# Will this change to a Trainium2 kernel pass its check?

The kernel runs 3 model parts in a row (unet, mamba780, pythia1b) on the 8 cores of one Trainium2 chip. It is written with Tile and Bass and kept as a source tree under src/, which a build step joins into one file. The check builds it, runs it in the instruction-level simulator with the race detector on, and compares the outputs with a reference. The source before the change passes.

## The change

~~~diff
--- a/src/common/stream.py
+++ b/src/common/stream.py
@@ -13,10 +13,9 @@
     for dst, src in parts:
         queue.dma_start(out=dst, in_=src).then_inc(k.small[slot], 16)
     done[(k.small[slot], 16 * len(parts))] = [tensor[:]]
-def vectors(k, name, loads, more=(0, [])):
+def vectors(k, name, loads):
     done = {}
     with k.tc.tile_critical(name=name, done=done):
-        issue(k, done, more)
         for slot, tensor, parts in loads:
             together(k, done, slot, tensor, parts, k.nc.sync)
 def start(k, x, first, weights):
--- a/src/loads.py
+++ b/src/loads.py
@@ -19,31 +19,27 @@
     return 0, [(k.s.xt, k.s.xt[:], k.i["unet_x"][:, :].rearrange("(a p) c -> p a c", p=128))]
 def first(k):
     return 1, taps(k.s.wc1, k.i["unet_w_c1"])
-def second(k):
-    return 4, attention(k, "q", 0, 256)[0:1] + attention(k, "k", 128, 320)[0:1]
 def conv0(k):
-    return 6, taps(k.s.wc2, k.i["unet_w_c2"]) + attention(k, "q", 0, 256)[1:] + attention(k, "k", 128, 320)[1:] + attention(k, "v", 384, 512)[0:1]
+    return 4, taps(k.s.wc2, k.i["unet_w_c2"]) + attention(k, "q", 0, 256) + attention(k, "k", 128, 320) + attention(k, "v", 384, 512)[0:1]
 def conv1(k):
     s, out = k.s, k.i["unet_w_o"]
     by_head = out[0:1024, :].rearrange("(r h p) n -> h p r n", h=2, p=64)
     return 12, (attention(k, "v", 384, 512)[1:] + [(s.wos, s.wos[:], out[1024:1280, :].rearrange("(i p) n -> p i n", p=64)), (s.wo0, s.wo0[:], by_head[0]), (s.wo1, s.wo1[:], by_head[1])]
-                + by_chunk(k.s.pq, k.i["pythia1b_w_q"][:, :], 2))
+                + cache(s.kn, k.i["pythia1b_k_past"]) + by_chunk(s.pq, k.i["pythia1b_w_q"][:, :], 2))
 def qkv(k):
     s, i = k.s, k.i
     u, half = i["mamba780_w_u"], [(0, 5), (5, 10)]
     low = u[:, k.low()]
-    return 2, (repeated(s.wdt, i["mamba780_w_dt"][:, :], [(0, 10)]) + repeated(s.wu, k.own(u[:, :], 384), half)
+    return 5, (repeated(s.wdt, i["mamba780_w_dt"][:, :], [(0, 10)]) + repeated(s.wu, k.own(u[:, :], 384), half)
                + [(s.wdb, s.wdb[:, 0:10, 96:128], rows(low[0:1280], 10)), (s.wdb, s.wdb[:, 10:12, 96:128], rows(low[1280:1536], 2))])
 def scores(k):
     s, i = k.s, k.i
-    return 8, repeated(s.wz, i["mamba780_w_z"][:, :], [(0, 5), (5, 10)])
-def keys(k):
-    return 11, cache(k.s.kn, k.i["pythia1b_k_past"])
+    return 12, repeated(s.wz, i["mamba780_w_z"][:, :], [(0, 5), (5, 10)])
 def project(k):
-    return 6, by_chunk(k.s.wmo, k.i["mamba780_w_o"][:, :], 3) + by_chunk(k.s.pup, k.i["pythia1b_w_up"][:, :], 8)
+    return 15, by_chunk(k.s.wmo, k.i["mamba780_w_o"][:, :], 3) + by_chunk(k.s.pup, k.i["pythia1b_w_up"][:, :], 8)
 def tail(k):
-    return 1, cache(k.s.val, k.i["pythia1b_v_past"]) + by_chunk(k.s.po, k.i["pythia1b_w_o"][:, :], 2)
+    return 10, cache(k.s.val, k.i["pythia1b_v_past"]) + by_chunk(k.s.po, k.i["pythia1b_w_o"][:, :], 2)
 def mix(k):
     i = k.i
-    return 6, by_chunk(k.s.pk, i["pythia1b_w_k"][:, :], 2) + by_chunk(k.s.pv, i["pythia1b_w_v"][:, :], 2) + by_chunk(k.s.pdown, k.i["pythia1b_w_down"][:, :], 8)
+    return 15, by_chunk(k.s.pk, i["pythia1b_w_k"][:, :], 2) + by_chunk(k.s.pv, i["pythia1b_w_v"][:, :], 2) + by_chunk(k.s.pdown, k.i["pythia1b_w_down"][:, :], 8)
 
--- a/src/pythia/cache.py
+++ b/src/pythia/cache.py
@@ -1,16 +1,16 @@
 def turn_keys(k, first, last, banks):
     nc, s = k.nc, k.s
-    n = last - first
-    done = {(k.pe, n): [s.kn[:], s.ident[:]], (k.act, n - n // 2): [s.kt[:], *k.whole(banks[0])], (k.dve, n // 2): [s.kt[:], *k.whole(banks[1])]}
+    n, ring = last - first, len(banks)
+    done = {(k.pe, n): [s.kn[:], s.ident[:]], (k.act, n - n // 2): [s.kt[:], *k.whole(*banks[0::2])], (k.dve, n // 2): [s.kt[:], *k.whole(*banks[1::2])]}
     with k.tc.tile_critical(name=f"pythia_keys{first}", done=done):
         for i in range(n):
-            g = first + i
-            if i >= 2:
-                nc.tensor.wait_ge(k.dve if i % 2 else k.act, i // 2)
+            g, bank = first + i, banks[i % ring]
+            if i >= ring:
+                nc.tensor.wait_ge(k.dve if i % 2 else k.act, (i - ring) // 2 + 1)
             for q in range(4):
-                m = nc.tensor.matmul(k.bank(banks[i % 2], 128, 128, 128 * q), lhsT=s.kn[:, 2 * g + q // 2, 128 * (q % 2) : 128 * (q % 2) + 128], rhs=s.ident[:], start=True, stop=True)
+                m = nc.tensor.matmul(k.bank(bank, 128, 128, 128 * q), lhsT=s.kn[:, 2 * g + q // 2, 128 * (q % 2) : 128 * (q % 2) + 128], rhs=s.ident[:], start=True, stop=True)
             m.then_inc(k.pe, 1)
-            src = k.bank(banks[i % 2]).rearrange("p (q e s) -> p e q s", q=2, e=2)
+            src = k.bank(bank).rearrange("p (q e s) -> p e q s", q=2, e=2)
             if i % 2:
                 nc.vector.wait_ge(k.pe, i + 1)
                 nc.vector.tensor_copy(s.kt[:, :, 2 * g : 2 * g + 2, :], src).then_inc(k.dve, 1)
--- a/src/pythia/plan.py
+++ b/src/pythia/plan.py
@@ -5,7 +5,7 @@
     ("pk", "w_pythia", 8192, (128, 16, 256), BF),
     ("pv", "w_pythia", 16384, (128, 16, 256), BF),
     ("pup", "w_pythia", 24576, (128, 16, 1024), BF),
-    ("kn", "w_unet", 18432, (128, 24, 256), BF),
+    ("kn", "w_pythia", 24576, (128, 24, 256), BF),
     ("po", "w_pythia", 57344, (128, 2, 2048), BF),
     ("kt", "w_pythia", 65536, (128, 2, 24, 128), BF),
     ("val", "w_mamba", 18432, (128, 24, 256), BF),
--- a/src/schedule.py
+++ b/src/schedule.py
@@ -13,7 +13,7 @@
     consts.first(k)
     consts.second(k)
     k.read_index()
-    stream.vectors(k, "unet_biases", vectors.heads(k), loads.second(k))
+    stream.vectors(k, "unet_biases", vectors.heads(k))
     u_in.intake(k)
     conv.first(k, loads.conv0(k), consts.third)
     stream.vectors(k, "mamba_vectors", vectors.mamba(k))
@@ -21,14 +21,14 @@
     conv.second(k, loads.conv1(k))
     stream.vectors(k, "pythia_vectors", vectors.pythia(k))
     u_qkv.project(k, loads.qkv(k))
-    u_at.attend(k, loads.scores(k), loads.keys(k))
+    u_at.attend(k, loads.scores(k))
     vectors.turn_mamba(k)
     steps.prepare(k)
     vectors.turn_pythia(k)
     m_in.prepare(k)
     proj.output(k)
     m_pr.taps(k)
-    cache.turn_keys(k, 0, 6, (6, 7))
+    cache.turn_keys(k, 0, 12, (4, 5, 6, 7))
 def mamba(k):
     proj.send_rows(k)
     m_pr.project(k, loads.project(k))
@@ -42,7 +42,6 @@
     p_in.norm(k)
     gates.gate(k, 2)
     gates.grams(k)
-    cache.turn_keys(k, 6, 12, (6, 7))
     ssd.mix(k, loads.mix(k))
     heads.heads(k)
     k.nc.sync.dma_start(out=k.o[0][:, :], in_=k.y0d[:, 0:1280])
--- a/src/unet/attention.py
+++ b/src/unet/attention.py
@@ -86,7 +86,7 @@
         v.wait_ge(k.pe, BACK[h])
         v.tensor_scalar(hd.mix[h][:], k.bank(BANKP[h], 64), head(s, "bv_own")[64 * h : 64 * h + 64], None, OP.add).then_inc(k.dve, 1)
     maxima("s", 0, 1), maxima(0, 0, 1, 2, 3), maxima(1, 0, 1), norm("s"), maxima(1, 2, 3), norm(0), copy(0), norm(1), copy(1)
-def attend(k, loads, behind):
+def attend(k, loads):
     s = k.s
     hd = Heads(s)
     with exchange.opened(k, [s.mixs_all[:], s.mix0_all[:], s.mix1_all[:]], 3) as cc:
@@ -95,7 +95,6 @@
                 (k.dve, 15): [s.mix0[:]], (k.dve, 18): [s.mix1[:], *every, *k.whole(0, 2, 4, 5, 6, 7)]}
         with k.tc.tile_critical(name="unet_attention", done=done):
             stream.issue(k, done, loads, [(k.pe, 3)])
-            stream.issue(k, done, behind, [(k.pe, 16)])
             tensor_engine(k, hd)
             scalar_engine(k, hd)
             vector_engine(k, hd)
~~~

## Review

The diff moves tile kn from w_unet 18432 to w_pythia 24576, the offset that the diff also prints for pup, and loads it from conv1 instead of behind attention. Which tiles does src/ place in w_pythia, w_unet and w_mamba, at which offsets and shapes, so that the neighbours of the new kn range can be worked out?

~~~text
$ grep -rnE '"w_(pythia|unet|mamba)"' src
src/mamba/plan.py:3:    ("wz", "w_mamba", 0, (128, 12, 384), BF),
src/mamba/plan.py:4:    ("wmo", "w_mamba", 9216, (128, 24, 192), BF),
src/mamba/plan.py:5:    ("wu", "w_mamba", 18432, (128, 12, 384), BF),
src/mamba/plan.py:6:    ("wdt", "w_mamba", 33024, (128, 12, 6), BF),
src/mamba/plan.py:7:    ("wdb", "w_mamba", 33184, (128, 12, 128), BF),
src/mamba/plan.py:11:    ("mgall2", "w_mamba", 0, (128, 8, 384), BF),
src/mamba/plan.py:13:    ("sel5", "w_unet", 15616, (26, 5, 128), BF),
src/mamba/plan.py:15:    ("bcall", "w_unet", 4096, (32, 8, 384), BF),
src/pythia/plan.py:3:    ("pdown", "w_unet", 0, (128, 8, 2048), BF),
src/pythia/plan.py:4:    ("pq", "w_pythia", 0, (128, 16, 256), BF),
src/pythia/plan.py:5:    ("pk", "w_pythia", 8192, (128, 16, 256), BF),
src/pythia/plan.py:6:    ("pv", "w_pythia", 16384, (128, 16, 256), BF),
src/pythia/plan.py:7:    ("pup", "w_pythia", 24576, (128, 16, 1024), BF),
src/pythia/plan.py:8:    ("kn", "w_unet", 18432, (128, 24, 256), BF),
src/pythia/plan.py:9:    ("po", "w_pythia", 57344, (128, 2, 2048), BF),
src/pythia/plan.py:10:    ("kt", "w_pythia", 65536, (128, 2, 24, 128), BF),
src/pythia/plan.py:11:    ("val", "w_mamba", 18432, (128, 24, 256), BF),
src/pythia/plan.py:15:    ("hwa", "w_mamba", 33184, (128, 16, 24), F32),
src/pythia/plan.py:16:    ("ha", "w_mamba", 34720, (128, 16, 24), BF),
src/pythia/plan.py:17:    ("hwm", "w_unet", 32768, (128, 16, 24), F32),
src/pythia/plan.py:20:    ("qkv", "w_mamba", 30720, (128, 6, 24), F32),
src/pythia/plan.py:21:    ("qb", "w_mamba", 31296, (128, 2, 24), BF),
src/pythia/plan.py:22:    ("rtmp", "w_mamba", 31392, (128, 2, 24), F32),
src/pythia/plan.py:23:    ("prod", "w_mamba", 31584, (128, 2, 24), F32),
src/pythia/plan.py:24:    ("st", "w_mamba", 31776, (128, 24), F32),
src/pythia/plan.py:25:    ("pex", "w_mamba", 31872, (24, 129), F32),
src/pythia/plan.py:26:    ("pp", "w_mamba", 32416, (24, 130), BF),
src/pythia/plan.py:27:    ("sm", "w_mamba", 32704, (24, 4), F32),
src/pythia/plan.py:28:    ("ptk", "w_mamba", 32736, (128, 24), BF),
src/pythia/plan.py:29:    ("dg", "w_mamba", 32800, (24, 24), BF),
src/pythia/plan.py:30:    ("mixf", "w_mamba", 32864, (128, 2, 24), F32),
src/pythia/plan.py:31:    ("mixk", "w_mamba", 33056, (128, 2, 24), BF),
src/pythia/plan.py:32:    ("hid", "w_mamba", 33152, (128, 8, 24), BF),
src/pythia/plan.py:33:    ("up", "w_pythia", 0, (128, 8, 24), F32),
src/pythia/plan.py:34:    ("part", "w_pythia", 768, (128, 384), F32),
src/pythia/plan.py:35:    ("parts8", "w_pythia", 2304, (128, 8, 48), F32),
src/pythia/plan.py:36:    ("fsum", "w_pythia", 3840, (128, 48), F32),
src/pythia/plan.py:37:    ("xb", "w_pythia", 4064, (24, 256), F32),
src/pythia/plan.py:38:    ("bsl", "w_pythia", 5088, (24, 2, 256), BF),
src/pythia/plan.py:39:    ("xsl", "w_pythia", 6112, (24, 256), BF),
(67 lines in all)
~~~

The diff places kn at w_pythia 24576 with 24*256*2 = 12288 bytes, so 24576 to 36864, inside pup; the listing, from before the change, still has it at w_unet 18432; 27 further lines were cut off. The cut lines likely name src/unet, since mamba and pythia were shown. Which tiles of src/unet lie in w_pythia, and do any share bytes 24576 to 36864?

~~~text
$ grep -rnE '"w_(pythia|unet|mamba)"' src/unet
src/unet/plan.py:3:    ("wc1", "w_unet", 0, (128, 3, 10, 160), BF),
src/unet/plan.py:4:    ("wc2", "w_unet", 9600, (128, 3, 10, 160), BF),
src/unet/plan.py:5:    ("wqkv", "w_unet", 19200, (128, 10, 576), BF),
src/unet/plan.py:6:    ("wo0", "w_unet", 30720, (64, 8, 160), BF),
src/unet/plan.py:8:    ("wos", "w_unet", 33280, (64, 4, 160), BF),
src/unet/plan.py:11:    ("mix0_all", "w_unet", 4096, (64, 8, 512), BF),
src/unet/plan.py:34:    ("y0b", "w_unet", 12288, (32, 512), BF),
src/unet/plan.py:35:    ("y0tok", "w_unet", 13312, (128, 4, 160), BF),
src/unet/plan.py:36:    ("y0a", "w_unet", 14592, (128, 512), BF),
src/unet/plan.py:39:    ("mixtok0", "w_unet", 0, (128, 4, 64), BF),
src/unet/plan.py:40:    ("mixtok1", "w_unet", 512, (128, 4, 64), BF),
src/unet/plan.py:41:    ("mixtoks", "w_unet", 1024, (128, 2, 64), BF),
src/unet/plan.py:42:    ("mix0", "w_unet", 1280, (64, 512), BF),
src/unet/plan.py:43:    ("mix1", "w_unet", 2304, (64, 512), BF),
src/unet/plan.py:44:    ("mixs", "w_unet", 3328, (64, 256), BF),
~~~

None of the 15 lines of src/unet lies in w_pythia, so kn at 24576 meets no tile of that list; pup shares its first 12288 bytes, and 12 cut lines stay unread. From the schedule hunk: in which order do conv1, turn_keys, m_pr.project and the later users stand in src/schedule.py, and which work now stands between the kn reads and the pup load?

~~~text
$ cat -n src/schedule.py | sed -n '1,60p'
1	from src import last, loads
2	from src.common import consts, stream, vectors
3	from src.mamba import gates, intake as m_in, output as m_out, project as m_pr, ssd, steps, tail as m_tail
4	from src.pythia import cache, heads, intake as p_in, output as p_out
5	from src.unet import attention as u_at, conv, intake as u_in, proj, qkv as u_qkv
6	def run(k):
7	    with k.tc.manual_schedule():
8	        unet(k)
9	        mamba(k)
10	        pythia(k)
11	def unet(k):
12	    stream.start(k, loads.start(k), vectors.residues(k), loads.first(k))
13	    consts.first(k)
14	    consts.second(k)
15	    k.read_index()
16	    stream.vectors(k, "unet_biases", vectors.heads(k), loads.second(k))
17	    u_in.intake(k)
18	    conv.first(k, loads.conv0(k), consts.third)
19	    stream.vectors(k, "mamba_vectors", vectors.mamba(k))
20	    vectors.turn_heads(k)
21	    conv.second(k, loads.conv1(k))
22	    stream.vectors(k, "pythia_vectors", vectors.pythia(k))
23	    u_qkv.project(k, loads.qkv(k))
24	    u_at.attend(k, loads.scores(k), loads.keys(k))
25	    vectors.turn_mamba(k)
26	    steps.prepare(k)
27	    vectors.turn_pythia(k)
28	    m_in.prepare(k)
29	    proj.output(k)
30	    m_pr.taps(k)
31	    cache.turn_keys(k, 0, 6, (6, 7))
32	def mamba(k):
33	    proj.send_rows(k)
34	    m_pr.project(k, loads.project(k))
35	    m_in.local_moves(k)
36	    m_tail.tail(k, loads.tail(k))
37	    m_out.send_tail(k)
38	    gates.gate(k, 0)
39	    p_in.receive(k, m_out.tail)
40	    gates.gate(k, 1)
41	def pythia(k):
42	    p_in.norm(k)
43	    gates.gate(k, 2)
44	    gates.grams(k)
45	    cache.turn_keys(k, 6, 12, (6, 7))
46	    ssd.mix(k, loads.mix(k))
47	    heads.heads(k)
48	    k.nc.sync.dma_start(out=k.o[0][:, :], in_=k.y0d[:, 0:1280])
49	    p_in.residual(k)
50	    p_out.down(k)
51	    m_out.scales(k)
52	    last.last(k)
~~~

src/schedule.py:29-34 shows proj.output, m_pr.taps, turn_keys, proj.send_rows and m_pr.project in that order, so the kn reads stand one block or more before the pup load. From the changed hunk of stream.py and the altered integers in loads.py: what does that first integer select, which queue do the loads use, and what waits does issue place before each?

~~~text
$ cat -n src/common/stream.py | sed -n '1,50p'
1	SLOTS = 16
2	DEPTH = 3
3	def issue(k, done, loads, gate=()):
4	    first, units = loads
5	    for sem, value in gate:
6	        k.nc.sync.wait_ge(sem, value)
7	    for n, (tensor, dst, src) in enumerate(units):
8	        if n >= DEPTH:
9	            k.nc.sync.wait_ge(k.ring[(first + n - DEPTH) % SLOTS], 16)
10	        k.nc.sync.dma_start(out=dst, in_=src).then_inc(k.ring[(first + n) % SLOTS], 16)
11	        done[(k.ring[(first + n) % SLOTS], 16)] = [tensor[:]]
12	def together(k, done, slot, tensor, parts, queue):
13	    for dst, src in parts:
14	        queue.dma_start(out=dst, in_=src).then_inc(k.small[slot], 16)
15	    done[(k.small[slot], 16 * len(parts))] = [tensor[:]]
16	def vectors(k, name, loads, more=(0, [])):
17	    done = {}
18	    with k.tc.tile_critical(name=name, done=done):
19	        issue(k, done, more)
20	        for slot, tensor, parts in loads:
21	            together(k, done, slot, tensor, parts, k.nc.sync)
22	def start(k, x, first, weights):
23	    done = {}
24	    with k.tc.tile_critical(name="first_loads", done=done):
25	        issue(k, done, x)
26	        for slot, tensor, parts in first:
27	            together(k, done, slot, tensor, parts, k.nc.scalar)
28	        issue(k, done, weights, [(k.small[slot], 16 * len(parts))])
~~~

src/common/stream.py:1-11 shows the integer is the first of 16 ring slots, loads run on nc.sync, and from the fourth unit on the queue waits for slot first+n-3 to reach 16. How many units does each function of src/loads.py return, so that the slot each block takes before and after the change can be counted?

~~~text
$ cat -n src/loads.py | sed -n '1,52p'
1	def rows(src, c):
2	    return src.rearrange("(p c) n -> p c n", c=c)
3	def taps(w, src):
4	    return [(w, w[:, j], rows(src[j], 10)) for j in (1, 0, 2)]
5	def attention(k, n, own, sh):
6	    src, w = k.i["unet_w_" + n], k.s.wqkv
7	    return [(w, w[:, :, own : own + 128], rows(k.own(src[:, :], 128), 10)), (w, w[:, :, sh : sh + 64], rows(k.shared(src[:, :]), 10))]
8	def repeated(w, src, cuts):
9	    main = rows(src[0:1280], 10)
10	    return [(w, w[:, lo:hi, :], main[:, lo:hi, :]) for lo, hi in cuts] + [(w, w[:, 10:12, :], rows(src[1280:1536], 2))]
11	def by_chunk(w, src, n):
12	    chunks = src.rearrange("(c p) n -> p c n", p=128)
13	    step = chunks.shape[1] // n
14	    return [(w, w[:, step * i : step * i + step, :], chunks[:, step * i : step * i + step, :]) for i in range(n)]
15	def cache(w, src):
16	    by_position = src[:, 0].rearrange("b s e -> s b e")
17	    return [(w, w[:, b : b + 8, :], by_position[:, b : b + 8, :]) for b in (0, 8, 16)]
18	def start(k):
19	    return 0, [(k.s.xt, k.s.xt[:], k.i["unet_x"][:, :].rearrange("(a p) c -> p a c", p=128))]
20	def first(k):
21	    return 1, taps(k.s.wc1, k.i["unet_w_c1"])
22	def second(k):
23	    return 4, attention(k, "q", 0, 256)[0:1] + attention(k, "k", 128, 320)[0:1]
24	def conv0(k):
25	    return 6, taps(k.s.wc2, k.i["unet_w_c2"]) + attention(k, "q", 0, 256)[1:] + attention(k, "k", 128, 320)[1:] + attention(k, "v", 384, 512)[0:1]
26	def conv1(k):
27	    s, out = k.s, k.i["unet_w_o"]
28	    by_head = out[0:1024, :].rearrange("(r h p) n -> h p r n", h=2, p=64)
29	    return 12, (attention(k, "v", 384, 512)[1:] + [(s.wos, s.wos[:], out[1024:1280, :].rearrange("(i p) n -> p i n", p=64)), (s.wo0, s.wo0[:], by_head[0]), (s.wo1, s.wo1[:], by_head[1])]
30	                + by_chunk(k.s.pq, k.i["pythia1b_w_q"][:, :], 2))
31	def qkv(k):
32	    s, i = k.s, k.i
33	    u, half = i["mamba780_w_u"], [(0, 5), (5, 10)]
34	    low = u[:, k.low()]
35	    return 2, (repeated(s.wdt, i["mamba780_w_dt"][:, :], [(0, 10)]) + repeated(s.wu, k.own(u[:, :], 384), half)
36	               + [(s.wdb, s.wdb[:, 0:10, 96:128], rows(low[0:1280], 10)), (s.wdb, s.wdb[:, 10:12, 96:128], rows(low[1280:1536], 2))])
37	def scores(k):
38	    s, i = k.s, k.i
39	    return 8, repeated(s.wz, i["mamba780_w_z"][:, :], [(0, 5), (5, 10)])
40	def keys(k):
41	    return 11, cache(k.s.kn, k.i["pythia1b_k_past"])
42	def project(k):
43	    return 6, by_chunk(k.s.wmo, k.i["mamba780_w_o"][:, :], 3) + by_chunk(k.s.pup, k.i["pythia1b_w_up"][:, :], 8)
44	def tail(k):
45	    return 1, cache(k.s.val, k.i["pythia1b_v_past"]) + by_chunk(k.s.po, k.i["pythia1b_w_o"][:, :], 2)
46	def mix(k):
47	    i = k.i
48	    return 6, by_chunk(k.s.pk, i["pythia1b_w_k"][:, :], 2) + by_chunk(k.s.pv, i["pythia1b_w_v"][:, :], 2) + by_chunk(k.s.pdown, k.i["pythia1b_w_down"][:, :], 8)
~~~

Counted from src/loads.py with the diff applied: conv0 has 3+2+2+1 = 8 units on slots 4-11, conv1 1+3+3+2 = 9 on 12-15 and 0-4, qkv 2+3+2 = 7 on 5-11, scores 3 on 12-14, project 11 from 15, tail 5 from 10. Open: the pup overwrite of kn, ring resets between blocks, banks 4-5. Where does src/ issue loads with which gate, and where are ring, bank and whole defined?

~~~text
$ grep -rnE 'stream\.issue|k\.ring|ring =|\.ring|def (bank|whole|low)|tile_critical\(|sem_clear|clear' src
src/mamba/gates.py:7:    with k.tc.tile_critical(name=f"mamba_gate{n}", done=done):
src/mamba/gates.py:17:    with k.tc.tile_critical(name="mamba_grams", done={(k.pe, 1): [s.bcall[:]], (k.act, 1): [s.gt[:], *k.whole(0)], (k.act, 2): [s.spare[:], s.mhalf[:]]}):
src/mamba/output.py:12:    with k.tc.tile_critical(name="mamba_tail_out", done=done):
src/mamba/output.py:26:    with k.tc.tile_critical(name="mamba_scales", done=done):
src/mamba/output.py:39:    with k.tc.tile_critical(name=f"mamba_out{tt}", done=done):
src/mamba/tail.py:12:    with k.tc.tile_critical(name="mamba_tail", done=done):
src/mamba/tail.py:13:        stream.issue(k, done, loads)
src/mamba/project.py:96:        with k.tc.tile_critical(name="mamba_project", done=done):
src/mamba/project.py:97:            stream.issue(k, done, loads, [(k.dve, 10)])
src/mamba/ssd.py:74:        with k.tc.tile_critical(name="mamba_mix", done=done):
src/mamba/ssd.py:75:            stream.issue(k, done, loads)
src/pythia/intake.py:18:    with k.tc.tile_critical(name="pythia_norm", done=done):
src/pythia/intake.py:50:    with k.tc.tile_critical(name="pythia_residual", done={(k.dve, 2): [s.xb[:], s.bsl[:], s.xsl[:]]}):
src/pythia/output.py:9:        with k.tc.tile_critical(name="pythia_down", done=done):
src/pythia/output.py:26:    with k.tc.tile_critical(name="pythia_sum", done=done):
src/pythia/cache.py:5:    with k.tc.tile_critical(name=f"pythia_keys{first}", done=done):
src/pythia/heads.py:90:    with k.tc.tile_critical(name="pythia_heads", done=done):
src/common/kit.py:7:        self.ring = [tc.alloc_semaphore(f"load{n}") for n in range(16)]
src/common/kit.py:15:    def bank(self, b, rows=128, cols=512, at=0):
src/common/kit.py:18:    def whole(self, *numbers):
src/common/kit.py:23:    def low(self):
src/common/arena.py:28:def banks(nc):
src/common/stream.py:9:            k.nc.sync.wait_ge(k.ring[(first + n - DEPTH) % SLOTS], 16)
src/common/stream.py:10:        k.nc.sync.dma_start(out=dst, in_=src).then_inc(k.ring[(first + n) % SLOTS], 16)
src/common/stream.py:11:        done[(k.ring[(first + n) % SLOTS], 16)] = [tensor[:]]
src/common/stream.py:18:    with k.tc.tile_critical(name=name, done=done):
src/common/stream.py:24:    with k.tc.tile_critical(name="first_loads", done=done):
src/unet/proj.py:14:        with k.tc.tile_critical(name="unet_proj", done=done):
src/unet/intake.py:23:        with k.tc.tile_critical(name="unet_intake", done=done):
src/unet/conv.py:51:        with k.tc.tile_critical(name=f"unet_conv{which}", done=done):
src/unet/conv.py:52:            stream.issue(k, done, loads, [(k.pe, 3)])
src/unet/attention.py:96:        with k.tc.tile_critical(name="unet_attention", done=done):
src/unet/attention.py:97:            stream.issue(k, done, loads, [(k.pe, 3)])
src/unet/attention.py:98:            stream.issue(k, done, behind, [(k.pe, 16)])
src/unet/qkv.py:14:    with k.tc.tile_critical(name="unet_qkv", done=done):
src/unet/qkv.py:15:        stream.issue(k, done, loads, [(k.pe, 1)])
~~~

The grep shows the gates: conv (k.pe, 3), qkv (k.pe, 1), attention (k.pe, 3) and (k.pe, 16), mamba_project (k.dve, 10), tail and mamba_mix none; it shows no clear in src/, and bank and whole stand in kit.py:15-22 unread. From src/mamba/project.py:96-97, where pup is loaded: what does the done map name, and which PSUM banks does project name?

~~~text
$ cat -n src/mamba/project.py | sed -n '50,110p'
50	    conv(1)
51	    for n in range(3):
52	        for i, c in enumerate(ORDER):
53	            m = t.matmul(k.bank(5, 128, TAIL, TAIL * n), lhsT=s.wz[:, c, 128 * n : 128 * n + 128], rhs=s.xg[:, c, CUT:T], start=i == 0, stop=i == CHUNKS - 1)
54	    m.then_inc(k.pe, 1)
55	    t.wait_ge(k.act, 13)
56	    conv(2)
57	def vector_engine(k):
58	    s, v = k.s, k.nc.vector
59	    intake.gains(k)
60	    intake.root(k, pe=17, dve=12)
61	    v.wait_ge(k.act, 13)
62	    v.tensor_mul(s.ub[LOW, UH : UH + T], k.bank(6, 128, T)[LOW], s.rbc[LOW]).then_inc(k.dve, 1)
63	    v.tensor_mul(s.rem[:], k.bank(6, 96, T), s.rbc[0:96]).then_inc(k.dve, 1)
64	    for n in range(3):
65	        v.wait_ge(k.pe, READY[n])
66	        v.tensor_mul(s.u[:, n, UH : UH + T], k.bank(BANK[n], 128, T), s.rbc[:]).then_inc(k.dve, 1)
67	    steps.running_sum(k, act=14, dve=18)
68	    v.wait_ge(k.pe, 23)
69	    v.tensor_tensor(s.gate24[:], k.bank(5, 128, 3 * TAIL).rearrange("p (n t) -> p n t", n=3), s.rbc[:, CUT:T].unsqueeze(1).broadcast_to([128, 3, TAIL]), OP.mult).then_inc(k.dve, 1)
70	def scalar_engine(k):
71	    s, a = k.s, k.nc.scalar
72	    def silu(n):
73	        a.wait_ge(k.pe, DONE[n])
74	        a.activation(s.act3[:, n, :], k.bank(CONV[n], 128, T), FN.Silu).then_inc(k.act, 1)
75	    ahead(k, FN.Softplus)
76	    intake.squares(k)
77	    a.wait_ge(k.pe, 19)
78	    a.copy(s.rbc[:], k.bank(3, 128, T)).then_inc(k.act, 1)
79	    steps.positive(k, dve=15)
80	    ahead(k, FN.Silu, 1)
81	    a.wait_ge(k.pe, 20)
82	    a.activation(s.bcl[:], k.bank(1, 32, T), FN.Silu).then_inc(k.act, 1)
83	    silu(0), silu(1)
84	    a.wait_ge(k.dve, 26)
85	    a.activation(s.gate24[:], s.gate24[:], FN.Silu).then_inc(k.act, 1)
86	    silu(2)
87	    ahead(k, FN.Exp, 2).then_inc(k.act, 1)
88	def project(k, loads):
89	    s = k.s
90	    x = [getattr(s, f"xf{n}")[:] for n in range(5)]
91	    with exchange.opened(k, [s.bcall[:]], 1) as cc:
92	        done = {(k.pe, 24): [*x, s.sel5[:], s.wu[:], s.wz[:], s.wdb[:], s.dtap[:], s.btap[:], s.ones[:], s.identf[:], s.u[:], s.ub[:], s.sq[:], s.rt[:], s.xg[:], *k.whole(*range(8))],
93	                (k.act, 15): [s.bcl[:]], (k.act, 20): [*x, s.spare[:], s.act3[:], s.gate24[:], s.dtv[:], s.sq[:], s.rbc[:], s.dtc[:], s.mhalf[:], *k.whole(0, 2, 7)],
94	                (k.dve, 26): [*x, s.xg[:], s.gamf[:], s.u[:], s.ub[:], s.rem[:], s.run[:], s.parts[:], s.hi[:], s.rt[:], s.rbc[:], s.gate24[:], s.ones96[:], s.dtc[:], *k.whole(0, 4, 5, 6, 7)],
95	                (k.pool, 1): [s.rt[:], s.mhalf[:]]}
96	        with k.tc.tile_critical(name="mamba_project", done=done):
97	            stream.issue(k, done, loads, [(k.dve, 10)])
98	            tensor_engine(k)
99	            vector_engine(k)
100	            scalar_engine(k)
101	        exchange.gather(k, cc, [(s.bcall[:], s.bcl[:], "R p f -> S p R f", None)])
~~~

The lines show pup is issued after (k.dve, 10), and the project done map names no kn or kt, so the order of kn before pup is sought in turn_keys and at block entry. Lines 53-82 use banks 1, 3, 5 and 6 by number, and line 92 lists all eight. In which file and lines of the libraries does it stand how Tile's critical section orders accesses with earlier blocks and resets its semaphores?

~~~text
$ grep -rnE 'def tile_critical|tile_critical|\bdone\b.*(sem|wait|critical)|manual_schedule' lib/concourse
(library or docs, not printed)
~~~

The grep pointed to tile_rust.pyi at line 849 for the definition and to integration.py for examples that use it. Reading the definition from there: which accesses does a section with a done map wait for at entry, on which engines, and are tiles of one arena with overlapping bytes, such as kn and pup, treated as conflicting; when are ring semaphores reset to zero?

~~~text
$ cat -n lib/concourse/tile_rust.pyi | sed -n '845,924p'
(library or docs, not printed)
~~~

Those stub lines give only the signature; they do not show entry waits, overlap or resets, so these stay open. The changed turn_keys depends on them for banks 4-5, kn and its counts of 12, 6 and 6. What do the pages in docs/ say that a critical section with a done map waits for, whether per byte range, and when it resets semaphores?

~~~text
$ grep -rnE 'done=|done map|`done`|tile_critical.*(wait|entry|clear|reset|overlap|section)' docs
(library or docs, not printed)
~~~

The grep pointed to programming-models/02-tile.md: lines 118-160 describe sections, with lines 147-160 on the done map, counts from entry and left-out tensors; the printed lines were cut. What is ordered by the map, who waits at entry, and what happens to overlapping tiles such as kn and pup that a map lists or leaves out?

~~~text
$ cat -n docs/trainium-docs/programming-models/02-tile.md | sed -n '116,166p'
(library or docs, not printed)
~~~

Lines 147-157 of 02-tile.md answer it: with a done map, body instructions wait for earlier work on their tensors, work after the section that depends on how it used a tile in the map waits for the value listed for that tile, tensors that alloc_sbuf_tensor_at placed on shared bytes under different names are aliases and, except among the instructions within one body, are ordered like overlapping accesses to one tensor, and the map's values count from the section's entry. turn_keys lists kn at (k.pe, 12), which orders pup. From schedule.py:29-33, do proj.output and send_rows hold or read banks 4-5 around turn_keys, and what does that map list?

~~~text
$ cat -n src/unet/proj.py | sed -n '1,60p'
1	from src.common import exchange
2	from src.common.types import OP
3	from src.common.vectors import UNET
4	from src.unet.config import T
5	def output(k):
6	    nc, s = k.nc, k.s
7	    t, v, a = nc.tensor, nc.vector, nc.scalar
8	    steps = [(s.wos[:, i, :], s.mixs_all[:].rearrange("p r f -> p (r f)")[:, i * T : i * T + T]) for i in range(4)]
9	    steps += [(w[:, r, :], mix[:, r, :]) for w, mix in ((s.wo0, s.mix0_all), (s.wo1, s.mix1_all)) for r in range(8)]
10	    xf = [getattr(s, f"xf{n}") for n in range(5)]
11	    with exchange.opened(k, [p[:] for p in xf], 5) as cc:
12	        done = {(k.pe, 2): [s.wos[:], s.wo0[:], s.wo1[:], s.mixs_all[:], s.mix0_all[:], s.mix1_all[:]], (k.pe, 5): [s.qsel[:], s.pb[:], s.ident[:]],
13	                (k.dve, 1): [s.y0a[:]], (k.dve, 2): [s.y0b[:], s.x1a[:], s.x1b[:], s.uvec[:], *k.whole(0, 2)], (k.act, 3): [s.y0tok[:], s.pb[:], *k.whole(2, 4, 5)]}
14	        with k.tc.tile_critical(name="unet_proj", done=done):
15	            for lo, hi in ((0, 4), (4, 12), (12, 20)):
16	                for n in range(lo, hi):
17	                    m = t.matmul(k.bank(2)[32 * (n % 4) : 32 * (n % 4) + 32], lhsT=steps[n][0][:, 4:160:5], rhs=steps[n][1], start=n < 4, stop=n >= 16)
18	                if hi == 20:
19	                    m.then_inc(k.pe, 1)
20	                for n in range(lo, hi):
21	                    for q in range(4):
22	                        m = t.matmul(k.bank(0)[32 * q : 32 * q + 32], lhsT=steps[n][0][:, q:160:5], rhs=steps[n][1], start=n == 0, stop=n == 19)
23	            m.then_inc(k.pe, 1)
24	            a.wait_ge(k.pe, 1)
25	            a.copy(s.pb[:], k.bank(2)).then_inc(k.act, 1)
26	            t.wait_ge(k.act, 1)
27	            t.matmul(k.bank(1, 32), lhsT=s.qsel[:], rhs=s.pb[:], start=True, stop=True).then_inc(k.pe, 1)
28	            for tile, (y, x1, ps) in enumerate(((s.y0a, s.x1a, k.bank(0)), (s.y0b, s.x1b, k.bank(1, 32)))):
29	                v.wait_ge(k.pe, 2 + tile)
30	                v.scalar_tensor_tensor(y[:], ps, s.uvec[0 : ps.shape[0], UNET.index("b_o"), tile : tile + 1], x1[:], OP.add, OP.add).then_inc(k.dve, 1)
31	            t.wait_ge(k.dve, 1)
32	            for g in range(4):
33	                m = t.matmul(k.bank(4, 128, 128, g * 128), lhsT=s.y0a[:, g * 128 : g * 128 + 128], rhs=s.ident[:], start=True, stop=True)
34	            m.then_inc(k.pe, 1)
35	            t.wait_ge(k.dve, 2)
36	            for g in range(4):
37	                m = t.matmul(k.bank(5, 128, 32, 32 * g), lhsT=s.y0b[:, g * 128 : g * 128 + 128], rhs=s.ident[0:32, 0:32], start=True, stop=True)
38	            m.then_inc(k.pe, 1)
39	            tok = s.y0tok[:].rearrange("p g (m r) -> p g r m", r=5)
40	            a.wait_ge(k.pe, 4)
41	            for g in range(4):
42	                m = a.copy(tok[:, g, 0:4, :], k.bank(4, 128, 128, g * 128).rearrange("p (r m) -> p r m", r=4))
43	            m.then_inc(k.act, 1)
44	            a.wait_ge(k.pe, 5)
45	            a.copy(tok[:, :, 4, :], k.bank(5, 128, 128).rearrange("p (g m) -> p g m", g=4)).then_inc(k.act, 1)
46	        exchange.gather(k, cc, exchange.channels(xf, s.y0a, s.y0b, 384))
47	def send_rows(k):
48	    rows = k.y0d[:, 0:1280].rearrange("(a p) c -> p a c", p=128)
49	    with exchange.opened(k, [rows], 1, stream="rows") as cc:
50	        exchange.gather(k, cc, [(rows, k.s.y0tok[:], "R p a c -> S p a (R c)", None)])
~~~

proj.py:12-45 answers it: banks 4 and 5 are read by the scalar copies at lines 42 and 45 and listed at (k.act, 3), and send_rows at 47-50 sends y0tok and names no bank. Still open are the 12 cut placement lines and the unread conv body. Does the changed kernel pass with kn at w_pythia 24576, four-bank turning and the new slots?

## Verdict

1. The change moves kn to w_pythia 24576, loads it in conv1, turns all 12 groups before mamba and renumbers ring slots.
2. Bytes: kn takes 24*256*2 = 12288, so 24576-36864, inside pup, clear of pv below and po at 57344. pup loads in mamba_project (project.py:96-97), after turn_keys (schedule.py:31-34). turn_keys lists kn at (k.pe, 12); 02-tile.md:153-154 orders aliases at section edges, so pup waits. This risk weighs most and closes.
3. Banks 4-5: proj.py:42 and 45 read them, line 13 lists them at (k.act, 3). send_rows (47-50) reads y0tok. mamba_project's writes to banks 4-7 follow turn_keys' listed act and dve values.
4. Bank ring: for i >= 4 the wait (i-4)//2+1 is the copy of group i-4: i=4 gives 1, i=11 gives 4, which is group 7. Counts 12, 6, 6 match.
5. Slots: conv0 8 from 4, conv1 9 from 12, qkv 7 from 5, scores 3 from 12, project 11 from 15, tail 5 from 10, mix 12 from 15. None repeats within a section. By 02-tile.md:157, Tile keeps count of a listed semaphore up to the close of the context and raises the body's own wait_ge on it by what had been counted when the section began; an increment made on this core is held back while the preceding section still has some of its count to make.
6. Queue: stream.py:8-9 waits for earlier loads.
7. Open: kt's second half is now written before norm and gates; the 12 cut placement lines could share it. Likely harmless. The conv body is unread; its gate is unchanged.

Forecast: passes.

## The check

~~~text
tile_stack_unet_mamba780_pythia1b.py: 36 modules, 1562 lines
Relative error of output 0 in the simulator: 3.061e-03
Relative error of output 1 in the simulator: 4.607e-03
Relative error of output 2 in the simulator: 5.397e-03
1 passed
~~~

## What the pass rests on

The check answers that the changed kernel passes, with relative errors 3.061e-03, 4.607e-03 and 5.397e-03. The order of kn before pup may have a second guard, since the last vector copy of turn_keys waits for (k.pe, 12) ahead of the (k.dve, 10) gate. The new bank wait has no second guard in the hunk. Does lowering it by one copy make the check fail?

With four banks, the tensor engine reaches bank 4 again at group 4 and must wait for the first scalar copy, and reaches bank 5 again at group 5 and must wait for the first vector copy. The value (i - ring) // 2 + 1 is exactly the copy of group i - 4. Without the added one, groups 4 and 5 wait for zero copies and each later group for one copy too few, so the matmuls write a bank whose copy to kt may still be reading. The race detector should report a data race on those PSUM banks.

~~~diff
--- a/src/pythia/cache.py
+++ b/src/pythia/cache.py
@@ -6,7 +6,7 @@
         for i in range(n):
             g, bank = first + i, banks[i % ring]
             if i >= ring:
-                nc.tensor.wait_ge(k.dve if i % 2 else k.act, (i - ring) // 2 + 1)
+                nc.tensor.wait_ge(k.dve if i % 2 else k.act, (i - ring) // 2)
             for q in range(4):
                 m = nc.tensor.matmul(k.bank(bank, 128, 128, 128 * q), lhsT=s.kn[:, 2 * g + q // 2, 128 * (q % 2) : 128 * (q % 2) + 128], rhs=s.ident[:], start=True, stop=True)
             m.then_inc(k.pe, 1)
~~~

Data race: the build should succeed, and the race detector likely stops the run with a RaceCondition between a matmul of pythia_keys0 writing a bank in 4-7 and the copy of the group four earlier.

~~~text
tile_stack_unet_mamba780_pythia1b.py: 36 modules, 1562 lines
E   concourse.bass_interp.WorkerRaceCondition: Worker process crashed during simulation: 1 (exit code 1), 2 (exit code 1), 3 (exit code 1), 4 (exit code 1), 5 (exit code 1), 6 (exit code 1), 7 (exit code 1), 8 (exit code 1)
E   Worker 1 raised bass_rust.PsumBankConflict: PSUM bank conflict (core 0): PE WRITE(bank4) and the earlier Activation READ(bank4) both use PSUM bank 4, partitions 0-31, and nothing orders them: the earlier instruction is Activation instruction #53 and engine PE is only synchronized with Activation instructions through #52. Two engines may not access one 2048-byte PSUM bank within the same 32-partition quadrant at the same time, reads included and whether or not their bytes overlap (here partitions 0-127 on Activation and 0-127 on PE): the bank is one single-ported RAM per partition and the hardware does not arbitrate. On trn2 the NEFF runs to completion and NRT reports TRAINIUM_NC_ERROR_TYPE_PSUM_COLLISION (NRT_EXEC_COMPLETED_WITH_ERR, code 1004), a colliding read can return corrupted data and a colliding Activation or DVE write is mostly dropped; measured for every pairing of a PE write, an Activation read or write and a DVE read or write in one block, clean across quadrants and across banks. Order the two with a semaphore wait, or put them on different banks. (neuron-cc's schedul
E   Prior Instruction I-1667 : ACT TensorCopy wait:S[PE_88]>=12 out=[dt.bfloat16@timed_kernel/kt_247_set:[[6144, 128], [3072, 2], [1, 256]]] in=[dt.float32@bank4_set:[[512, 128], [128, 2], [256, 2], [1, 128]]]  update:S[act]++1 layer=timed_kernel
E   Current Instruction I-1687 :  PE Matmult wait:S[act]>=36 out=[dt.float32@bank4_set:[[512, 128], [1, 128]]] in=[dt.bfloat16@timed_kernel/ident_94_set:[[128, 128], [1, 128]], dt.bfloat16@timed_kernel/kn_245_set+2048:[[6144, 128], [1, 128]]] start_tensor_calc=True stop_tensor_calc=True tile_size=(128, 128) tile_position=(0, 0)  layer=timed_kernel
E   Prior READ AP: PhysicalAccessPattern(ap=[[512, 128], [128, 2], [256, 2], [1, 128]], offset=0, dtype=dt.float32, dynamic_ap_info=None, memref='bank4', memsetref='bank4_set', shape_register=None, bass_ap=None)
E   Current WRITE AP: PhysicalAccessPattern(ap=[[512, 128], [1, 128]], offset=0, dtype=dt.float32, dynamic_ap_info=None, memref='bank4', memsetref='bank4_set', shape_register=None, bass_ap=None)
E   Prior Instruction Traceback:
E     File "test_sim_stack_unet_mamba780_pythia1b.py", line 1161, in test_tile_stack_unet_mamba780_pythia1b
E       _rtest()
E     File "test_sim_stack_unet_mamba780_pythia1b.py", line 867, in test_tile_stack_unet_mamba780_pythia1b
E       _ret = tile_stack_unet_mamba780_pythia1b_kernel(tc, ins, outs)
E     File "src/main.py:27, in tile_stack_unet_mamba780_pythia1b_kernel
E       schedule__run(k)
E     File "src/schedule.py:8, in schedule__run
E       schedule__unet(k)
E     File "src/schedule.py:31, in schedule__unet
E       pythia_cache__turn_keys(k, 0, 12, (4, 5, 6, 7))
E     File "src/pythia/cache.py:19, in pythia_cache__turn_keys
E       nc.scalar.copy(s.kt[:, :, 2 * g : 2 * g + 2, :], src).then_inc(k.act, 1)
E   Current Instruction Traceback:
E     File "test_sim_stack_unet_mamba780_pythia1b.py", line 1161, in test_tile_stack_unet_mamba780_pythia1b
E       _rtest()
E     File "test_sim_stack_unet_mamba780_pythia1b.py", line 867, in test_tile_stack_unet_mamba780_pythia1b
E       _ret = tile_stack_unet_mamba780_pythia1b_kernel(tc, ins, outs)
E     File "src/main.py:27, in tile_stack_unet_mamba780_pythia1b_kernel
E       schedule__run(k)
E     File "src/schedule.py:8, in schedule__run
E       schedule__unet(k)
E     File "src/schedule.py:31, in schedule__unet
E       pythia_cache__turn_keys(k, 0, 12, (4, 5, 6, 7))
E     File "src/pythia/cache.py:11, in pythia_cache__turn_keys
E       m = nc.tensor.matmul(k.bank(bank, 128, 128, 128 * q), lhsT=s.kn[:, 2 * g + q // 2, 128 * (q % 2) : 128 * (q % 2) + 128], rhs=s.ident[:], start=True, stop=True)
E   (The other workers' errors are in this exception's `raised`, and on stderr.)
1 failed
~~~

## Why

In src/pythia/cache.py, turn_keys now cycles through banks 4 to 7. From group 4 on, the tensor engine waits on k.act or k.dve for (i - ring) // 2 + 1 copies, the last being that of group i - 4, and the check passed. With one copy fewer the run failed: worker 1 raised PsumBankConflict on bank 4, between a matmul's write at cache.py:11 and the scalar engine's earlier read at cache.py:19, with nothing ordering them. The runs do not isolate kn's move into pup's bytes, which the (k.dve, 10) gate may also guard, or the new ring slots. In these runs turn_keys held where each reuse of a bank within the section waited for the copy of the group that last filled it, and failed where that count was one lower.

Read before the verdict: src/schedule.py:1-60, src/common/stream.py:1-50, src/loads.py:1-52, src/mamba/project.py:50-110, lib/concourse/tile_rust.pyi:845-924, docs/trainium-docs/programming-models/02-tile.md:116-166, src/unet/proj.py:1-60.
